# Will this change to a Trainium2 kernel pass its check?

The kernel runs 3 model parts in a row (persimmon, moonl, qwen317) on the 8 cores of one Trainium2 chip. It is written with Tile and Bass and kept as a source tree under src/, which a build step joins into one file. The check builds it, runs it in the instruction-level simulator with the race detector on, and compares the outputs with a reference. The source before the change passes.

## The change

~~~diff
--- a/src/common/attend.py
+++ b/src/common/attend.py
@@ -23,7 +23,7 @@
     def __init__(self, job, view):
         m = job.mem
         self.job, self.view = job, view
-        self.score_banks = Ring([m.banks[0:2], m.banks[2:4]])
+        self.score_pairs, self.score_banks = Ring([m.banks[0:2], m.banks[2:4]]), m.ring(*view.score_banks)
         self.flip_banks, self.mix_bank = m.ring(4, 5), m.banks[6]
         self.out_banks, self.late_banks = m.ring(7), m.ring(7, 0, 1, 2, 3)
         self.third_banks = m.ring(3)
@@ -59,8 +59,9 @@
             yield self.output(self.late_banks)
     def scores(self, u):
         job, pe = self.job, self.job.pe
-        banks = self.score_banks.next()
-        u.pair, u.banks = banks[0].pair, banks if u.keys > 512 else banks[:1]
+        u.banks = self.score_pairs.next() if u.keys > 512 else [self.score_banks.next()]
+        u.pair = u.banks[0].pair
+        u.s = u.pair[:, : u.keys] if u.keys > 512 else u.banks[0].f32[:, : u.keys]
         job.touch(u.pair, job.mem.table16, *self.view.operands[0])
         hold(pe, *(b.free for b in u.banks), *self.view.score_marks(u.tile))
         for start in range(0, u.keys, 512):
@@ -68,14 +69,14 @@
             terms = self.view.score_terms(u.head, u.tile, slice(start, stop))
             for j, (q, k) in enumerate(terms):
                 ends = stop < u.keys and j == len(terms) - 1
-                pe.matmul(u.pair[:, start:stop], q, k, start=j == 0, stop=ends)
-        u.scored = job.P.tick(pe.matmul(u.pair[:, u.keys - 128 : u.keys], job.ident, job.causal, start=False, stop=True))
+                pe.matmul(u.s[:, start:stop], q, k, start=j == 0, stop=ends)
+        u.scored = job.P.tick(pe.matmul(u.s[:, u.keys - 128 : u.keys], job.ident, job.causal, start=False, stop=True))
     def soften(self, u):
         job = self.job
         u.probs, room = self.probs.next(), self.rooms.next()
         top, u.total = room[:, 0:1], room[:, 1:2]
         job.touch(u.pair, self.room, u.probs.t)
-        u.p, s = u.probs.t[:, : u.keys], u.pair[:, : u.keys]
+        u.p, s = u.probs.t[:, : u.keys], u.s
         hold(job.dve, u.scored)
         maxed = job.V.tick(job.dve.tensor_reduce(top, s, AX.X, Op.max, negate=True))
         hold(job.act, maxed, u.probs.free)
--- a/src/moonl/attention.py
+++ b/src/moonl/attention.py
@@ -5,6 +5,7 @@
 class View:
     prefix, heads, chunks, chunks_a_step = "m_", HEADS, 3, 3
     dve_copies = maximum_last = True
+    score_banks = 2, 0, 1
     def __init__(self, job, marks):
         self.job, self.mem, self.marks = job, job.mem, marks
         m = job.mem
--- a/src/persimmon/attention.py
+++ b/src/persimmon/attention.py
@@ -3,6 +3,7 @@
 class View:
     prefix, heads, chunks, chunks_a_step = "p_", HEADS, 4, 1
     dve_copies = False
+    score_banks = 0, 2
     maximum_last = False
     def __init__(self, job):
         self.job, self.mem = job, job.mem
--- a/src/persimmon/middle.py
+++ b/src/persimmon/middle.py
@@ -8,7 +8,7 @@
 def blocks_of(ap, n):
     return ap[:, : BLOCKS * n].rearrange("p (k r) -> p k r", k=BLOCKS)
 def sum_columns(job, group, banks):
-    m, act, dve, tiles = job.mem, job.act, job.dve, GROUPS[group]
+    m, act, tiles = job.mem, job.act, GROUPS[group]
     half, first, width = tiles[0] // 3, RUN * (tiles[0] % 3), RUN * len(tiles) * BLOCKS
     rows, received, res = getattr(m, f"rows{half}"), [getattr(m, f"recv{t}") for t in tiles], getattr(m, f"resP{group}")
     job.touch(rows, res, m.sumsP)
@@ -20,22 +20,25 @@
     hold(act, full)
     for i, bank in enumerate(banks):
         cut = slice(share * i, share * i + share)
-        copied = job.A.tick(act.activation(m.sumsP[:, cut], bank.f32[:, :share], Act.Copy))
-    hold(dve, copied)
-    for i, bank in enumerate(banks):
-        bank.free = job.V.tick(dve.tensor_copy(flat[:, share * i : share * i + share], bank.f32[:, :share]))
-    return copied, bank.free
-def center(job, group, summed, bank):
-    m, act, dve, n, (copied, kept) = job.mem, job.act, job.dve, RUN * len(GROUPS[group]), summed
-    res, sums, centered = getattr(m, f"resP{group}"), blocks_of(m.sumsP, n), blocks_of(m.centeredP, n)
-    job.touch(res, m.sumsP, m.centeredP, m.squaresP, m.scaledP, m.vec_cols, bank.pair)
-    full = totals(job, lambda k: sums[:, k, :], BLOCKS, n, bank, copied)
-    hold(dve, full, kept)
-    mean = over_blocks(bank.f32[:, :n], BLOCKS)
-    bank.free = job.V.tick(dve.scalar_tensor_tensor(centered, mean, -1.0 / WIDTH, res[:], Op.mult, Op.add))
-    hold(act, bank.free)
+        act.activation(m.sumsP[:, cut], bank.f32[:, :share], Act.Copy)
+        bank.free = job.A.tick(act.activation(flat[:, cut], bank.f32[:, :share], Act.Copy))
+    return bank.free
+def mean(job, group, copied, bank):
+    m, n = job.mem, RUN * len(GROUPS[group])
+    sums = blocks_of(m.sumsP, n)
+    job.touch(m.sumsP, m.meansP)
+    hold(job.act, totals(job, lambda k: sums[:, k, :], BLOCKS, n, bank, copied))
+    bank.free = job.A.tick(job.act.activation(m.meansP[:, :n], bank.f32[:, :n], Act.Copy, scale=-1.0 / WIDTH))
+    return bank.free
+def center(job, group, totalled):
+    m, act, dve, n = job.mem, job.act, job.dve, RUN * len(GROUPS[group])
+    res, centered = getattr(m, f"resP{group}"), blocks_of(m.centeredP, n)
+    job.touch(res, m.centeredP, m.squaresP, m.scaledP, m.meansP, m.vec_cols)
+    hold(dve, totalled)
+    last = job.V.tick(dve.tensor_tensor(centered, res[:], over_blocks(m.meansP[:, :n], BLOCKS), Op.add))
+    hold(act, last)
     squared = job.A.tick(act.activation(m.squaresP[:, : BLOCKS * n], m.centeredP[:, : BLOCKS * n], Act.Square))
-    hold(dve, bank.free)
+    hold(dve, last)
     gain = over_rows(all_columns(job, "persimmon_g_m", BLOCKS), n)
     return squared, job.V.tick(dve.tensor_tensor(blocks_of(m.scaledP, n), centered, gain, Op.mult))
 def root(job, group, centered, bank):
--- a/src/persimmon/plan.py
+++ b/src/persimmon/plan.py
@@ -55,6 +55,7 @@
     for name, dtype, at in (("sums", BF16, 162816), ("squares", BF16, 164352), ("centered", F32, 165888), ("scaled", F32, 168960)):
         put(f"{name}P", (128, 768), dtype, at, (1, 4))
     put("rootsP", (128, 48), F32, 172032, (1, 4))
+    put("meansP", (128, 48), F32, 172224, (1, 4))
     for i in range(2):
         put(f"relu{i}", (128, 384), F32, 151552 + 1536 * i, (3, 4))
     attend.place(mem, "p_", 173056, (1, 2))
--- a/src/persimmon/program.py
+++ b/src/persimmon/program.py
@@ -57,12 +57,13 @@
         with job.section():
             summed = middle.sum_columns(job, group, [m.banks[5]])
             advance(steps, 1)
-            centered = middle.center(job, group, summed, m.banks[4])
+            totalled = middle.mean(job, group, summed, m.banks[4])
             advance(steps, 1)
-            rooted = middle.root(job, group, centered, m.banks[5])
+            centered = middle.center(job, group, totalled)
             advance(steps, 1)
+            rooted = middle.root(job, group, centered, m.banks[4])
+            rows = tile(t)
             normed = middle.norm(job, group, rooted)
-            rows = tile(t)
         x.scatter(received[t][:], rows[:])
         x.gather(getattr(m, f"gathered{group}")[:], normed[:])
     with job.section():
@@ -74,7 +75,7 @@
         up.blocks(0, range(0, 4))
         summed = middle.sum_columns(job, 2, m.banks[6:8])
         up.blocks(0, range(4, 5))
-        centered = middle.center(job, 2, summed, m.banks[4])
+        centered = middle.center(job, 2, middle.mean(job, 2, summed, m.banks[4]))
         up.blocks(0, range(5, 6))
         normed = middle.norm(job, 2, middle.root(job, 2, centered, m.banks[5]))
     x.gather(m.gathered2[:, :, :8], normed[:, :8])
~~~

## Review

Nothing has been read yet. The change alters attention score banks, the middle of persimmon and its SBUF plan. What does common/attend.py hold around scores, soften, output and the bank rings before the change?

~~~text
$ cat -n src/common/attend.py | sed -n '1,80p'
1	from concourse import mybir
2	from src.common.arena import BF16, F32
3	from src.common.order import Ring, Slot, hold
4	Op, Act = mybir.AluOpType, mybir.ActivationFunctionType
5	AX = mybir.AxisListType
6	def place(mem, prefix, at, phases):
7	    for i in range(2):
8	        mem.place(f"{prefix}probs{i}", (128, 768), BF16, at + 1536 * i, phases)
9	        mem.place(f"{prefix}probsT{i}", (128, 768), BF16, at + 3072 + 1536 * i, phases)
10	        mem.place(f"{prefix}mixT{i}", (128, 256), BF16, at + 6144 + 512 * i, phases)
11	    mem.place(f"{prefix}soft_room", (128, 8), F32, at + 7168, phases)
12	def advance(steps, n):
13	    for _ in range(n):
14	        assert next(steps) is None
15	def finish(steps):
16	    while (done := next(steps)) is None:
17	        pass
18	    return done
19	class Unit:
20	    def __init__(self, tile, head):
21	        self.tile, self.head, self.keys = tile, head, 128 * (tile + 1)
22	class Attention:
23	    def __init__(self, job, view):
24	        m = job.mem
25	        self.job, self.view = job, view
26	        self.score_banks = Ring([m.banks[0:2], m.banks[2:4]])
27	        self.flip_banks, self.mix_bank = m.ring(4, 5), m.banks[6]
28	        self.out_banks, self.late_banks = m.ring(7), m.ring(7, 0, 1, 2, 3)
29	        self.third_banks = m.ring(3)
30	        pair = lambda name: Ring([Slot(getattr(m, f"{view.prefix}{name}{i}")) for i in range(2)])
31	        self.probs, self.flips, self.mixes = pair("probs"), pair("probsT"), pair("mixT")
32	        self.room = getattr(m, f"{view.prefix}soft_room")
33	        self.rooms = Ring([self.room[:, 2 * i : 2 * i + 2] for i in range(4)])
34	        self.chunks, self.copies = [], []
35	    def tiles(self, tiles, send):
36	        units = [Unit(t, h) for t in tiles for h in range(self.view.heads)]
37	        n = len(units)
38	        last = self.view.maximum_last
39	        for i in range(-2, n + 1):
40	            if i + 2 < n:
41	                self.scores(units[i + 2])
42	            if 0 <= i + 1 < n and not last:
43	                self.soften(units[i + 1])
44	            done = [self.output(self.out_banks)] if len(self.chunks) > 1 and self.view.chunks_a_step > 1 else []
45	            if 0 <= i < n:
46	                self.flip(units[i])
47	            if i >= 1:
48	                self.mix(units[i - 1])
49	            if 0 <= i + 1 < n and last:
50	                self.soften(units[i + 1])
51	            if self.chunks:
52	                done.append(self.output(self.out_banks))
53	            if self.chunks and self.view.chunks_a_step > 2:
54	                done.append(self.output(self.third_banks if i > 3 else self.out_banks))
55	            if i >= 1 and units[i - 1].head == self.view.heads - 1:
56	                self.collect(units[i - 1], send())
57	            yield done[-1] if done else None
58	        while self.chunks:
59	            yield self.output(self.late_banks)
60	    def scores(self, u):
61	        job, pe = self.job, self.job.pe
62	        banks = self.score_banks.next()
63	        u.pair, u.banks = banks[0].pair, banks if u.keys > 512 else banks[:1]
64	        job.touch(u.pair, job.mem.table16, *self.view.operands[0])
65	        hold(pe, *(b.free for b in u.banks), *self.view.score_marks(u.tile))
66	        for start in range(0, u.keys, 512):
67	            stop = min(start + 512, u.keys)
68	            terms = self.view.score_terms(u.head, u.tile, slice(start, stop))
69	            for j, (q, k) in enumerate(terms):
70	                ends = stop < u.keys and j == len(terms) - 1
71	                pe.matmul(u.pair[:, start:stop], q, k, start=j == 0, stop=ends)
72	        u.scored = job.P.tick(pe.matmul(u.pair[:, u.keys - 128 : u.keys], job.ident, job.causal, start=False, stop=True))
73	    def soften(self, u):
74	        job = self.job
75	        u.probs, room = self.probs.next(), self.rooms.next()
76	        top, u.total = room[:, 0:1], room[:, 1:2]
77	        job.touch(u.pair, self.room, u.probs.t)
78	        u.p, s = u.probs.t[:, : u.keys], u.pair[:, : u.keys]
79	        hold(job.dve, u.scored)
80	        maxed = job.V.tick(job.dve.tensor_reduce(top, s, AX.X, Op.max, negate=True))
~~~

Lines 26 and 60 to 72 showed that scores took pairs 0-1 and 2-3 in turn, using the first bank alone up to 512 keys, and waited on free of the banks in u.banks. What do lines 81 to 136 show about who sets free, and about tile slots of u.pair?

~~~text
$ cat -n src/common/attend.py | sed -n '81,136p'
81	        hold(job.act, maxed, u.probs.free)
82	        u.exped = job.A.tick(job.act.activation(u.p, s, Act.Exp, bias=top, accum_out=u.total))
83	        for bank in u.banks:
84	            bank.free = u.exped
85	    def flip(self, u):
86	        job, dve, pe = self.job, self.job.dve, self.job.pe
87	        hold(dve, u.exped)
88	        inverted = job.V.tick(dve.reciprocal(u.total, u.total))
89	        hold(dve, inverted)
90	        ready = job.V.tick(dve.tensor_scalar(u.p, u.p, u.total, None, Op.mult))
91	        u.bank = self.flip_banks.next()
92	        job.touch(u.bank.pair, self.room, u.probs.t, job.mem.table16)
93	        hold(pe, ready, u.bank.free)
94	        for k in range(u.tile + 1):
95	            cut = slice(128 * k, 128 * k + 128)
96	            last = pe.transpose(u.bank.b16[:, cut], u.p[:, cut], job.ident)
97	        u.probs.free = u.turned = job.P.tick(last)
98	    def mix(self, u):
99	        job, pe, view = self.job, self.job.pe, self.view
100	        u.flips = self.flips.next()
101	        job.touch(u.flips.t, self.mix_bank.pair, u.bank.pair, *view.operands[1])
102	        hold(job.dve, u.turned, u.flips.free)
103	        u.bank.free = job.V.tick(job.dve.tensor_copy(u.flips.t[:, : u.keys], u.bank.b16[:, : u.keys]))
104	        hold(pe, u.bank.free, *view.value_marks(u.tile))
105	        if u.head == 0:
106	            hold(pe, self.mix_bank.free)
107	        rows, cols = view.mix_place(u.head)
108	        for k in range(u.tile + 1):
109	            flipped = u.flips.t[:, 128 * k : 128 * k + 128]
110	            last = pe.matmul(self.mix_bank.f32[rows, cols], view.values(u.head, k), flipped, start=k == 0, stop=k == u.tile)
111	        u.flips.free = u.mixed = job.P.tick(last)
112	    def collect(self, u, out):
113	        job, slot = self.job, self.mixes.next()
114	        job.touch(slot.t, self.mix_bank.pair)
115	        hold(job.act, u.mixed, slot.free)
116	        self.mix_bank.free = job.A.tick(job.act.activation(slot.t[:], self.mix_bank.f32[:, :256], Act.Copy))
117	        self.chunks = [(u.tile, slot, self.mix_bank.free, out, n) for n in range(self.view.chunks)]
118	    def output(self, banks):
119	        job, pe, view = self.job, self.job.pe, self.view
120	        tile, slot, mixed, out, n = self.chunks.pop(0)
121	        bank, cut = banks.next(), slice(512 * n, 512 * n + 512)
122	        job.touch(bank.pair, slot.t, out, *view.operands[2])
123	        hold(pe, mixed, bank.free, *view.out_marks)
124	        for k in range(2):
125	            last = pe.matmul(bank.f32, slot.t[:, 128 * k : 128 * k + 128], view.out_weights(k, cut), start=k == 0, stop=k == 1)
126	        slot.free = self.read = job.P.tick(last)
127	        if (banks is self.late_banks or view.dve_copies) and n % 2:
128	            hold(job.dve, slot.free)
129	            bank.free = job.V.tick(job.dve.tensor_copy(out[:, cut], bank.f32))
130	        else:
131	            hold(job.act, slot.free)
132	            bank.free = job.A.tick(job.act.activation(out[:, cut], bank.f32, Act.Copy))
133	        self.copies.append(bank.free)
134	        if n == view.chunks - 1:
135	            copies, self.copies = self.copies, []
136	            return tile, out, copies
~~~

Lines 60 to 72 showed scores waiting on the free mark of each bank in u.banks. What does the persimmon program do in sections around middle, and on which banks?

~~~text
$ cat -n src/persimmon/program.py | sed -n '1,80p'
1	from src.common.attend import advance, finish
2	from src.common.warm import keep
3	from src.persimmon import attention, middle, mlp, tail
4	from src.persimmon.opening import Opening
5	def opening(job, vectors):
6	    m, x, waiting = job.mem, job.exchange, []
7	    def step():
8	        done = next(steps)
9	        if done:
10	            job.result([done[1]], done[2])
11	            waiting.append(done[:2])
12	    with x.block([m.first1[:]], sends=1):
13	        with job.section():
14	            first = Opening(job)
15	        x.gather(m.first1[:], m.firstT1[:])
16	    with job.section():
17	        first.projections(vectors)
18	        steps = attention.begin(job).tiles(range(6), job.send_rows)
19	        advance(steps, 2)
20	        for t in (3, 4, 5):
21	            for i in range(4):
22	                first.quarter(t, i)
23	                step()
24	                if i == 0:
25	                    first.flip(t - 2, 7)
26	                    first.measure(t - 1)
27	                if i == 1:
28	                    first.finish(t - 1)
29	            first.begin(t)
30	        step()
31	        keep(job, job.mem.banks[5], 3)
32	        first.flip(4, 7)
33	        first.measure(5)
34	        step()
35	        keep(job, job.mem.banks[4], 3)
36	        step()
37	        keep(job, job.mem.banks[5], 3)
38	        first.finish(5)
39	        step()
40	        keep(job, job.mem.banks[4], 3)
41	        first.flip(5, 7)
42	        first.close()
43	    return first.own, steps, waiting
44	def attention_and_up(job, own, steps, waiting, begun, raised):
45	    m, x, job.own_marks = job.mem, job.exchange, own
46	    received = m.numbered("recv", range(6))
47	    def tile(t):
48	        _, rows, copies = finish(steps)
49	        job.result([rows], copies)
50	        return rows
51	    for t, rows in waiting:
52	        x.scatter(received[t][:], rows[:])
53	    with job.section():
54	        rows = tile(2)
55	    x.scatter(received[2][:], rows[:])
56	    for group, t in ((0, 3), (1, 4)):
57	        with job.section():
58	            summed = middle.sum_columns(job, group, [m.banks[5]])
59	            advance(steps, 1)
60	            centered = middle.center(job, group, summed, m.banks[4])
61	            advance(steps, 1)
62	            rooted = middle.root(job, group, centered, m.banks[5])
63	            advance(steps, 1)
64	            normed = middle.norm(job, group, rooted)
65	            rows = tile(t)
66	        x.scatter(received[t][:], rows[:])
67	        x.gather(getattr(m, f"gathered{group}")[:], normed[:])
68	    with job.section():
69	        rows = tile(5)
70	    x.scatter(received[5][:], rows[:])
71	    assert next(steps, None) is None
72	    up = mlp.Up(job)
73	    with job.section():
74	        up.blocks(0, range(0, 4))
75	        summed = middle.sum_columns(job, 2, m.banks[6:8])
76	        up.blocks(0, range(4, 5))
77	        centered = middle.center(job, 2, summed, m.banks[4])
78	        up.blocks(0, range(5, 6))
79	        normed = middle.norm(job, 2, middle.root(job, 2, centered, m.banks[5]))
80	    x.gather(m.gathered2[:, :, :8], normed[:, :8])
~~~

Line 84 showed soften setting free to the Exp activation for banks in u.banks; lines 56 to 67 showed middle steps between attention steps. How do middle's functions use banks, marks, sumsP, and rootsP?

~~~text
$ cat -n src/persimmon/middle.py | sed -n '1,56p'
1	from concourse import mybir
2	from src.common.columns import RUN, block_sums, over_blocks, over_rows, roots, totals
3	from src.common.order import hold
4	from src.common.tables import all_columns
5	from src.common.tables import own as own_selection
6	from src.persimmon.config import BLOCKS, EPS, GROUPS, WIDTH
7	Op, Act = mybir.AluOpType, mybir.ActivationFunctionType
8	def blocks_of(ap, n):
9	    return ap[:, : BLOCKS * n].rearrange("p (k r) -> p k r", k=BLOCKS)
10	def sum_columns(job, group, banks):
11	    m, act, dve, tiles = job.mem, job.act, job.dve, GROUPS[group]
12	    half, first, width = tiles[0] // 3, RUN * (tiles[0] % 3), RUN * len(tiles) * BLOCKS
13	    rows, received, res = getattr(m, f"rows{half}"), [getattr(m, f"recv{t}") for t in tiles], getattr(m, f"resP{group}")
14	    job.touch(rows, res, m.sumsP)
15	    hold(job.pe, *job.own_marks[half])
16	    selection = own_selection(job, 48)[:, first : first + RUN * len(tiles)]
17	    full = block_sums(job, received, BLOCKS, banks, (rows, selection))
18	    job.result(received, [full])
19	    flat, share = res[:].rearrange("p k r -> p (k r)"), width // len(banks)
20	    hold(act, full)
21	    for i, bank in enumerate(banks):
22	        cut = slice(share * i, share * i + share)
23	        copied = job.A.tick(act.activation(m.sumsP[:, cut], bank.f32[:, :share], Act.Copy))
24	    hold(dve, copied)
25	    for i, bank in enumerate(banks):
26	        bank.free = job.V.tick(dve.tensor_copy(flat[:, share * i : share * i + share], bank.f32[:, :share]))
27	    return copied, bank.free
28	def center(job, group, summed, bank):
29	    m, act, dve, n, (copied, kept) = job.mem, job.act, job.dve, RUN * len(GROUPS[group]), summed
30	    res, sums, centered = getattr(m, f"resP{group}"), blocks_of(m.sumsP, n), blocks_of(m.centeredP, n)
31	    job.touch(res, m.sumsP, m.centeredP, m.squaresP, m.scaledP, m.vec_cols, bank.pair)
32	    full = totals(job, lambda k: sums[:, k, :], BLOCKS, n, bank, copied)
33	    hold(dve, full, kept)
34	    mean = over_blocks(bank.f32[:, :n], BLOCKS)
35	    bank.free = job.V.tick(dve.scalar_tensor_tensor(centered, mean, -1.0 / WIDTH, res[:], Op.mult, Op.add))
36	    hold(act, bank.free)
37	    squared = job.A.tick(act.activation(m.squaresP[:, : BLOCKS * n], m.centeredP[:, : BLOCKS * n], Act.Square))
38	    hold(dve, bank.free)
39	    gain = over_rows(all_columns(job, "persimmon_g_m", BLOCKS), n)
40	    return squared, job.V.tick(dve.tensor_tensor(blocks_of(m.scaledP, n), centered, gain, Op.mult))
41	def root(job, group, centered, bank):
42	    m, n, (squared, scaled) = job.mem, RUN * len(GROUPS[group]), centered
43	    squares = blocks_of(m.squaresP, n)
44	    job.touch(m.squaresP, m.rootsP)
45	    return scaled, roots(job, lambda k: squares[:, k, :], BLOCKS, m.rootsP[:, :n], bank, 1.0 / WIDTH, EPS, squared)
46	def norm(job, group, rooted):
47	    m, dve, V, n, out = job.mem, job.dve, job.V, RUN * len(GROUPS[group]), getattr(job.mem, f"flipped{group}")
48	    scaled = blocks_of(m.scaledP, n)
49	    job.touch(m.scaledP, m.rootsP, m.vec_cols)
50	    hold(dve, *rooted)
51	    last = V.tick(dve.tensor_tensor(scaled, scaled, over_blocks(m.rootsP[:, :n], BLOCKS), Op.mult))
52	    hold(dve, last)
53	    bias = over_rows(all_columns(job, "persimmon_b_m", BLOCKS), n)
54	    normed = V.tick(dve.tensor_tensor(out[:], scaled, bias, Op.add))
55	    job.result([out], [normed])
56	    return out
~~~

In common/columns.py, which holds and touches do totals, block_sums and roots carry on the bank?

~~~text
$ cat -n src/common/columns.py | sed -n '1,43p'
1	from src.common.norms import inverse_root
2	from src.common.order import hold
3	from src.common.tables import adder
4	RUN = 16
5	def sums(job, tiles, blocks, bank):
6	    pe, pick, n = job.pe, adder(job, 0, RUN), len(tiles) * blocks
7	    job.touch(job.mem.table16, bank.pair)
8	    hold(pe, bank.free)
9	    for at in range(n):
10	        tile, k = tiles[at // blocks], at % blocks
11	        out = bank.f32[:, RUN * at : RUN * at + RUN]
12	        last = pe.matmul(out, tile[:, 128 * k : 128 * k + 128], pick, start=at == 0, stop=at == n - 1)
13	    return job.P.tick(last)
14	def block_sums(job, tiles, blocks, banks, base=None):
15	    pe, pick, n, share = job.pe, adder(job, 0, RUN), RUN * len(tiles), blocks // len(banks)
16	    job.touch(job.mem.table16, *(b.pair for b in banks))
17	    hold(pe, *(b.free for b in banks))
18	    place = lambda k: (banks[k // share].f32, n * (k % share))
19	    for k in range(blocks if base else 0):
20	        out, at = place(k)
21	        pe.matmul(out[:, at : at + n], base[0][:, 128 * k : 128 * k + 128], base[1], start=k % share == 0, stop=False)
22	    for k in range(blocks):
23	        out, at = place(k)
24	        for j, tile in enumerate(tiles):
25	            first, ends = not base and k % share == j == 0, k % share == share - 1 and j == len(tiles) - 1
26	            cut = slice(at + RUN * j, at + RUN * j + RUN)
27	            last = pe.matmul(out[:, cut], tile[:, 128 * k : 128 * k + 128], pick, start=first, stop=ends)
28	    return job.P.tick(last)
29	def totals(job, parts, blocks, n, bank, ready):
30	    pe = job.pe
31	    job.touch(job.mem.ones, bank.pair)
32	    hold(pe, ready, job.ones_ready, bank.free)
33	    for k in range(blocks):
34	        last = pe.matmul(bank.f32[:, :n], job.mem.ones[:], parts(k), start=k == 0, stop=k == blocks - 1)
35	    return job.P.tick(last)
36	def roots(job, squares, blocks, out, bank, scale, eps, squared):
37	    n = out.shape[-1]
38	    bank.free = inverse_root(job, out, bank.f32[:, :n], scale, eps, totals(job, squares, blocks, n, bank, squared))
39	    return bank.free
40	def over_rows(columns, n):
41	    return columns.unsqueeze(2).broadcast_to([128, columns.shape[-1], n])
42	def over_blocks(rows, blocks):
43	    return rows.unsqueeze(1).broadcast_to([128, blocks, rows.shape[-1]])
~~~

The diff changes sum_columns and center, adds mean, and moves a call of root from bank 5 to bank 4. Which lines of src/ call Attention, View, sum_columns, center, root, or the pieces of common/attend.py by name?

~~~text
$ grep -rnE 'Attention\(|View|sum_columns|center\(|root\(|attend\b|u\.pair|\.scores\(|soften|sumsP|resP|squaresP|centeredP|scaledP|meansP' src
src/ending.py:5:from src.qwen317 import attend, enter, finish, prepare, project
src/ending.py:24:        summed = middle.sum_columns(job, 1, m.banks[6])
src/ending.py:26:        rooted = middle.root(job, summed, m.banks[4])
src/ending.py:38:        summed = middle.sum_columns(job, 2, m.banks[6])
src/ending.py:43:        rooted = middle.root(job, summed, m.banks[7])
src/ending.py:67:        attend.turn(job, flip_bank)
src/ending.py:74:        scored = attend.scores(job, m.banks[5])
src/ending.py:75:        softened = attend.soften(job, m.banks[5], scored)
src/ending.py:76:        divided = attend.divide(job, softened)
src/ending.py:79:        attend.flip_weights(job, flip_bank, divided)
src/ending.py:82:        mixed = attend.values(job, m.banks[5])
src/handover.py:1:from src.common.attend import advance
src/qwen317/project.py:26:    scaled = inverse_root(job, m.stats3[:, 4:6], m.stats3[:, 2:4], 1.0 / HEAD, EPS, squared)
src/qwen317/enter.py:40:    bank.free = scaled = inverse_root(job, s(1), bank.f32[:ROWS, 0:1], 1.0 / WIDTH, EPS, job.P.tick(last))
src/qwen317/attend.py:29:def soften(job, bank, scored):
src/qwen317/attend.py:45:def divide(job, softened):
src/qwen317/attend.py:48:    hold(dve, softened, job.inverse3)
src/moonl/plan.py:3:from src.common import attend
src/moonl/plan.py:43:    attend.place(mem, "m_", 173056, (8, 8))
src/moonl/enter.py:39:    scaled = inverse_root(job, room[:n, 3:4], room[:n, 2:3], 1.0 / LATENT, EPS, squared)
src/moonl/attention.py:2:from src.common.attend import Attention
src/moonl/attention.py:5:class View:
src/moonl/attention.py:36:    return Attention(job, View(job, marks))
src/moonl/middle.py:10:def sum_columns(job, group, bank):
src/moonl/middle.py:33:def root(job, summed, bank):
src/moonl/program.py:1:from src.common.attend import advance, finish
src/moonl/program.py:18:        summed = middle.sum_columns(job, 0, m.banks[0])
src/moonl/program.py:22:        own = middle.norm(job, middle.root(job, summed, m.banks[4]))
src/common/columns.py:38:    bank.free = inverse_root(job, out, bank.f32[:, :n], scale, eps, totals(job, squares, blocks, n, bank, squared))
src/common/attend.py:41:                self.scores(units[i + 2])
src/common/attend.py:43:                self.soften(units[i + 1])
src/common/attend.py:50:                self.soften(units[i + 1])
src/common/attend.py:63:        u.pair, u.banks = banks[0].pair, banks if u.keys > 512 else banks[:1]
src/common/attend.py:64:        job.touch(u.pair, job.mem.table16, *self.view.operands[0])
src/common/attend.py:71:                pe.matmul(u.pair[:, start:stop], q, k, start=j == 0, stop=ends)
src/common/attend.py:72:        u.scored = job.P.tick(pe.matmul(u.pair[:, u.keys - 128 : u.keys], job.ident, job.causal, start=False, stop=True))
src/common/attend.py:73:    def soften(self, u):
src/common/attend.py:77:        job.touch(u.pair, self.room, u.probs.t)
src/common/attend.py:78:        u.p, s = u.probs.t[:, : u.keys], u.pair[:, : u.keys]
src/common/norms.py:9:def inverse_root(job, out, src, scale, eps, ready, first=0):
(75 lines in all)
~~~

In attend.py, scores of unit i+2 come before soften of unit i+1 sets free. In which tile order does moonl/program.py run its units?

~~~text
$ cat -n src/moonl/program.py | sed -n '1,27p'
1	from src.common.attend import advance, finish
2	from src.moonl import middle
3	from src.moonl.config import ORDER, WIDTH
4	def attention_and_middle(job, steps):
5	    m, x = job.mem, job.exchange
6	    def scatter(t, rows):
7	        x.scatter(getattr(m, f"recv{t}")[:, :WIDTH], rows[:, :WIDTH])
8	    def traced():
9	        _, rows, copies = finish(steps)
10	        job.result([rows], copies)
11	        return rows
12	    for t in ORDER[:3]:
13	        with job.section():
14	            rows = traced()
15	        scatter(t, rows)
16	    with job.section():
17	        advance(steps, 1)
18	        summed = middle.sum_columns(job, 0, m.banks[0])
19	        rows = traced()
20	    scatter(ORDER[3], rows)
21	    with job.section():
22	        own = middle.norm(job, middle.root(job, summed, m.banks[4]))
23	    x.gather(m.group0[:], own[:])
24	    with job.section():
25	        rows = traced()
26	    scatter(ORDER[4], rows)
27	    assert next(steps, None) is None
~~~

The diff's lines of moonl/attention.py give chunks 3 and maximum_last True but not the tile order. Where does handover.py start moonl attention, with which tiles, and what do bank users around it leave in free?

~~~text
$ cat -n src/handover.py | sed -n '1,80p'
1	from src.common.attend import advance
2	from src.moonl import attention, enter, project
3	from src.moonl.config import ORDER
4	from src.persimmon import mlp, tail
5	from src.qwen317 import plan as qwen317_plan
6	def enter_half(job, half):
7	    m = job.mem
8	    marks = [tail.columns_out(job, tiles, m.banks[6 + i]) for i, tiles in enumerate((((0, 1), (2,)), ((3, 4),))[half])]
9	    job.xT_marks[half] = marks[-1]
10	    return enter.square(job, half, marks[-1], "moonl_g_a")
11	def first_half(job, banks):
12	    m, x = job.mem, job.exchange
13	    for t in range(5):
14	        out = job.send_rows()
15	        with job.section():
16	            if t == 3:
17	                project.widen_angles(job)
18	                attention.silence_copy(job)
19	            wait = job.up_ready, *job.wdn_marks
20	            if t == 4:
21	                copies, _ = mlp.down(job, t, out, banks, wait, range(2))
22	                squared = enter_half(job, 0)
23	                copies += mlp.down(job, t, out, banks, wait, range(2, 4))[0]
24	            else:
25	                copies, _ = mlp.down(job, t, out, banks, wait)
26	            job.result([out], copies)
27	        x.scatter(getattr(m, f"recv{t}")[:], out[:])
28	    with job.section():
29	        own, normed = enter.norm(job, 0, squared, m.banks[5])
30	    x.gather(m.tokens0[:], own[:])
31	    return own, normed
32	def second_half(job, banks, own, normed):
33	    m, x, out = job.mem, job.exchange, job.send_rows()
34	    projection = project.Projection(job)
35	    with job.section():
36	        copies, _ = mlp.down(job, 5, out, banks, (), range(1))
37	        ready = enter.latent(job, 0, own, normed, m.banks[6])
38	        copies += mlp.down(job, 5, out, banks, (), range(1, 3))[0]
39	        lat = enter.flip_latent(job, 0, ready, m.banks[7])
40	        job.touch(out)
41	    x.gather(m.latent0[:], lat[:])
42	    with job.section():
43	        squared = enter_half(job, 1)
44	        rest, lowered = mlp.down(job, 5, out, banks, (), range(3, 4))
45	        job.result([out], [*copies, *rest])
46	    x.scatter(m.recv5[:], out[:])
47	    with job.section():
48	        own, normed = enter.norm(job, 1, squared, m.banks[5])
49	    x.gather(m.tokens1[:], own[:])
50	    with job.section():
51	        project.turn_tables(job, m.banks[4], [lowered])
52	        projection.arrange(0)
53	        ready = enter.latent(job, 1, own, normed, m.banks[6])
54	        qwen317_plan.load_keys(job, range(2), [job.P.last()])
55	        asked = projection.queries(0)
56	        job.result([m.tokens0], [asked])
57	        lat = enter.flip_latent(job, 1, ready, m.banks[7])
58	    x.gather(m.latent1[:], lat[:])
59	    return projection
60	def down_and_entry(job):
61	    m, x, banks, pages = job.mem, job.exchange, job.mem.ring(0, 1, 2, 3), tail.pages(job)
62	    job.xT_marks, job.normed_mark, job.latn_read = [None, None], None, None
63	    job.kcache_marks = [None] * 4
64	    projection = second_half(job, banks, *first_half(job, banks))
65	    steps = attention.begin(job, projection.marks).tiles(ORDER, job.send_rows)
66	    with job.section():
67	        projection.keys_values(0)
68	        advance(steps, 2)
69	        last = tail.columns_out(job, (5,), m.banks[4])
70	        tail.rows_out(job, 0, job.xT_marks[0], [m.banks[5], m.banks[7]])
71	        job.rows1_marks = tail.rows_out(job, 1, last, [m.banks[6], m.banks[4]])
72	    for i in (0, 2, 4):
73	        x.to_first(pages[i : i + 2], i)
74	    with job.section():
75	        advance(steps, 2)
76	        projection.banks, projection.swap_banks = m.ring(0, 1, 7), m.ring(4)
77	        projection.arrange(1)
78	        asked = projection.queries(1)
79	        job.result([m.tokens1], [asked])
80	        projection.keys_values(1)
~~~

Unit.keys is 128 times tile plus 1 at attend.py line 21, so tiles 4 and 5 take pairs. What are HEADS, GROUPS and where do tiles( calls stand, over all of src/?

~~~text
$ grep -rnE 'HEADS|GROUPS|\.tiles\(|advance\(|finish\(' src
src/handover.py:65:    steps = attention.begin(job, projection.marks).tiles(ORDER, job.send_rows)
src/handover.py:68:        advance(steps, 2)
src/handover.py:75:        advance(steps, 2)
src/moonl/config.py:2:HEADS, PLAIN, TURNED, VALUE = 2, 128, 64, 128
src/moonl/config.py:7:GROUPS = ((0, 1), (4,), (3, 2))
src/moonl/mlp.py:4:from src.moonl.config import BLOCKS, GROUPS, HIDDEN_BLOCKS, PLACES, WIDTH
src/moonl/mlp.py:13:        tokens, tiles = getattr(m, f"group{group}"), GROUPS[group]
src/moonl/project.py:4:from src.moonl.config import BLOCKS, HALVES, HEADS, LATENT_BLOCKS, PLAIN, SCALE, TILES, TURNED
src/moonl/project.py:27:    for h in range(HEADS):
src/moonl/project.py:62:        for h in range(HEADS):
src/moonl/project.py:78:        for h in range(HEADS):
src/moonl/project.py:105:        for h in range(HEADS):
src/moonl/project.py:111:        values = m.wlift[:].rearrange("p k (h e) -> p k h e", h=HEADS)
src/moonl/attention.py:4:from src.moonl.config import HEADS, VALUE
src/moonl/attention.py:6:    prefix, heads, chunks, chunks_a_step = "m_", HEADS, 3, 3
src/moonl/middle.py:6:from src.moonl.config import BLOCKS, EPS, GROUPS, WIDTH, places
src/moonl/middle.py:11:    m, act, dve, V, tiles = job.mem, job.act, job.dve, job.V, GROUPS[group]
src/moonl/middle.py:35:    m, n = job.mem, len(GROUPS[group])
src/moonl/middle.py:42:    m, n = job.mem, len(GROUPS[group])
src/moonl/program.py:9:        _, rows, copies = finish(steps)
src/moonl/program.py:17:        advance(steps, 1)
src/common/attend.py:12:def advance(steps, n):
src/common/attend.py:15:def finish(steps):
src/persimmon/config.py:2:HEADS, HEAD, TURN = 4, 64, 16
src/persimmon/config.py:3:COLS = HEADS * HEAD
src/persimmon/config.py:6:GROUPS = ((0, 1), (2,), (3, 4, 5))
src/persimmon/tail.py:5:from src.persimmon.config import BLOCKS, GROUPS, TILES
src/persimmon/tail.py:10:    for g, tiles in enumerate(GROUPS):
src/persimmon/tail.py:17:    group = next(g for g in range(len(GROUPS)) if tiles[0] in GROUPS[g])
src/persimmon/tail.py:19:    res, at = getattr(m, f"resP{group}"), RUN * (tiles[0] - GROUPS[group][0])
src/persimmon/opening.py:68:    def finish(self, t):
src/persimmon/opening.py:69:        self.rotation.finish(self.sets[t])
src/persimmon/opening.py:88:        self.finish(0)
src/persimmon/opening.py:95:        self.finish(1)
src/persimmon/mlp.py:4:from src.persimmon.config import BLOCKS, GROUPS, HIDDEN_BLOCKS, WIDTH
src/persimmon/mlp.py:13:        out = bank.f32[:, : 128 * len(GROUPS[group])]
src/persimmon/mlp.py:22:        tiles, width = GROUPS[group], 128 * len(GROUPS[group])
src/persimmon/attention.py:2:from src.persimmon.config import HEAD, HEADS
src/persimmon/attention.py:4:    prefix, heads, chunks, chunks_a_step = "p_", HEADS, 4, 1
src/persimmon/middle.py:6:from src.persimmon.config import BLOCKS, EPS, GROUPS, WIDTH
(53 lines in all)
~~~

handover.py line 65 runs ORDER and line 76 gives projection banks 0, 1 and 7; moonl heads are 2. What is ORDER, so that each unit's bank in the ring 2, 0, 1 and in the pairs can be listed?

~~~text
$ cat -n src/moonl/config.py | sed -n '1,17p'
1	TOKENS, TILES, WIDTH, BLOCKS = 640, 5, 1536, 12
2	HEADS, PLAIN, TURNED, VALUE = 2, 128, 64, 128
3	LATENT, LATENT_BLOCKS = 384, 3
4	HIDDEN_BLOCKS = 4
5	HALVES = ((0, 1, 2), (3, 4))
6	ORDER = (0, 1, 4, 3, 2)
7	GROUPS = ((0, 1), (4,), (3, 2))
8	PLACES = {0: 0, 1: 1, 3: 2, 2: 3, 4: 4}
9	RETURNED = ((0, 1), (4,), (2,), (3,))
10	EPS = 1e-6
11	SCALE = 0.093819419
12	def rows(half):
13	    return 16 * len(HALVES[half])
14	def places(tiles):
15	    at = [PLACES[t] for t in tiles]
16	    step = at[1] - at[0] if len(at) > 1 else 1
17	    return slice(at[0], at[-1] + 1, step)
~~~

ORDER is 0, 1, 4, 3, 2, so units 0 to 3 get banks 2, 0, 1, 2, units 4 and 5 the pairs, units 6 to 9 banks 0, 1, 2, 0. Handover then shares 0 and 1 with projections. Which banks and free marks does moonl/project.py use?

~~~text
$ cat -n src/moonl/project.py | sed -n '40,119p'
40	        job.touch(bank.pair)
41	        hold(pe, bank.free)
42	        for k in range(blocks):
43	            last = pe.matmul(bank.f32[:, :width], weights(k), source(k), start=k == 0, stop=k == blocks - 1)
44	        return bank, job.P.tick(last)
45	    def note(self, name, half, mark):
46	        for t in HALVES[half]:
47	            self.marks[name][t] = mark
48	    def queries(self, half):
49	        job, m, pe, dve, act, V = self.job, self.job.mem, self.job.pe, self.job.dve, self.job.act, self.job.V
50	        tokens, tiles = getattr(m, f"tokens{half}"), HALVES[half]
51	        width, part = 128 * len(tiles), slice(tiles[0], tiles[-1] + 1)
52	        source = lambda k: tokens[:, :, k, :]
53	        by_core = lambda ap: ap.rearrange("p (r t i) -> p r t i", r=8, t=len(tiles))
54	        by_tile = lambda ap: ap.rearrange("p t (r i) -> p r t i", r=8)
55	        job.touch(m.wq2, m.qnT, m.qrz, m.table16, m.turn2_0, m.turn2_1, m.qraw, m.qt, m.qx)
56	        hold(pe, *job.wq2_marks)
57	        raw = m.qraw[:, :width]
58	        bank, full = self.columns(half, lambda k: m.wq2[:, k, 256:], BLOCKS, source)
59	        hold(act, full, self.turned)
60	        dst = by_tile(raw.rearrange("p (t c) -> p t c", t=len(tiles)))
61	        bank.free = copied = job.A.tick(act.activation(dst, by_core(bank.f32[:, :width]), Act.Copy))
62	        for h in range(HEADS):
63	            bank, full = self.columns(half, lambda k: m.wq2[:, k, PLAIN * h : PLAIN * h + PLAIN], BLOCKS, source)
64	            hold(act, full)
65	            dst = by_tile(m.qnT[:, h, part, :])
66	            bank.free = job.A.tick(act.activation(dst, by_core(bank.f32[:, :width]), Act.Copy, scale=SCALE))
67	            self.note("qn", half, bank.free)
68	        swapped = self.swap_banks.next()
69	        job.touch(swapped.pair)
70	        hold(pe, copied, swapped.free)
71	        done = job.P.tick(pe.matmul(swapped.f32[:, :width], swap(job), raw, start=True, stop=True))
72	        flat = lambda t: t[:, part, :].rearrange("p t c -> p (t c)")
73	        hold(dve, copied, job.turn2_ready)
74	        dve.tensor_tensor(m.qt[:, :width], raw, flat(m.turn2_0), Op.mult)
75	        hold(dve, done)
76	        swapped.free = V.tick(dve.tensor_tensor(m.qx[:, :width], swapped.f32[:, :width], flat(m.turn2_1), Op.mult))
77	        hold(dve, swapped.free)
78	        for h in range(HEADS):
79	            rows = slice(TURNED * h, TURNED * h + TURNED)
80	            dst = m.qrz[rows, h, part, :].rearrange("p t c -> p (t c)")
81	            self.turned = V.tick(dve.tensor_tensor(dst, m.qt[rows, :width], m.qx[rows, :width], Op.add))
82	        self.note("qr", half, self.turned)
83	        return full
84	    def arrange(self, half):
85	        job, m, tiles, marks = self.job, self.job.mem, HALVES[half], []
86	        latent, part = getattr(m, f"latent{half}"), slice(tiles[0], tiles[-1] + 1)
87	        job.touch(m.krT, m.latp)
88	        by_tile = lambda ap: ap.rearrange("p t (r i) -> p r t i", r=8)
89	        for k in range(LATENT_BLOCKS + 1):
90	            dst = m.latp[:, k, part, :] if k < LATENT_BLOCKS else m.krT[:, part, :]
91	            src = latent[:, :, k, :].rearrange("p r (t i) -> p r t i", i=16)
92	            if k % 2:
93	                marks.append(job.A.tick(job.act.activation(by_tile(dst), src, Act.Copy)))
94	            else:
95	                marks.append(job.V.tick(job.dve.tensor_copy(by_tile(dst), src)))
96	        self.moved = marks[:LATENT_BLOCKS]
97	        self.note("kr", half, marks[-1])
98	        job.result([latent], marks[-2:])
99	    def keys_values(self, half):
100	        job, m, pe, dve, act, tiles = self.job, self.job.mem, self.job.pe, self.job.dve, self.job.act, HALVES[half]
101	        part, width = slice(tiles[0], tiles[-1] + 1), 128 * len(tiles)
102	        job.touch(m.wlift, m.knT, m.v2, m.latp)
103	        hold(pe, job.wlift_mark, *self.moved)
104	        source = lambda k: m.latp[:, k, part, :].rearrange("p t c -> p (t c)")
105	        for h in range(HEADS):
106	            bank, full = self.columns(half, lambda k: m.wlift[:, k, 256 * h : 256 * h + PLAIN], LATENT_BLOCKS, source)
107	            hold(act, full)
108	            dst = m.knT[:, h, part, :].rearrange("p t c -> p (t c)")
109	            bank.free = job.A.tick(act.activation(dst, bank.f32[:, :width], Act.Copy))
110	            self.note("kn", half, bank.free)
111	        values = m.wlift[:].rearrange("p k (h e) -> p k h e", h=HEADS)
112	        for t in tiles:
113	            bank = self.banks.next()
114	            job.touch(bank.pair)
115	            hold(pe, bank.free)
116	            for k in range(LATENT_BLOCKS):
117	                last = pe.matmul(bank.f32[:, :256], m.latp[:, k, t, :], values[:, k, :, PLAIN:], start=k == 0, stop=k == LATENT_BLOCKS - 1)
118	            full = job.P.tick(last)
119	            hold(dve, full)
~~~

Handover lines 66 to 80 move projections onto banks 0, 1 and 7 after unit 3 is scored on bank 2. In moonl/middle.py, does sum_columns wait on free of bank 0, where unit 9 now lies?

~~~text
$ cat -n src/moonl/middle.py | sed -n '1,45p'
1	from concourse import mybir
2	from src.common.columns import over_rows, roots, sums
3	from src.common.fold import fold
4	from src.common.order import hold
5	from src.common.tables import all_columns
6	from src.moonl.config import BLOCKS, EPS, GROUPS, WIDTH, places
7	Op, Act = mybir.AluOpType, mybir.ActivationFunctionType
8	def flat(ap):
9	    return ap.rearrange("p t k i -> p (t k i)")
10	def sum_columns(job, group, bank):
11	    m, act, dve, V, tiles = job.mem, job.act, job.dve, job.V, GROUPS[group]
12	    at, n = places(tiles), len(tiles)
13	    received = [getattr(m, f"recv{t}") for t in tiles]
14	    full = sums(job, received, BLOCKS, bank)
15	    job.result(received, [full])
16	    res = m.resT[:, at]
17	    width = 16 * BLOCKS * n
18	    job.touch(*(getattr(m, f"yP{t // 3}") for t in tiles), m.resT, m.squaresT, m.scaledT, m.vec_cols)
19	    hold(dve, full, *job.xT_marks)
20	    for j, t in enumerate(tiles):
21	        x = getattr(m, f"yP{t // 3}")[:, :BLOCKS, 16 * (t % 3) : 16 * (t % 3) + 16]
22	        part = bank.f32[:, 192 * j : 192 * j + 192].rearrange("p (k i) -> p k i", k=BLOCKS)
23	        bank.free = summed = V.tick(dve.tensor_tensor(m.resT[:, at.start + j], part, x, Op.add))
24	    hold(act, summed, job.normed_mark)
25	    squared = job.A.tick(act.activation(m.squaresT[:, :width], flat(res), Act.Square))
26	    hold(dve, summed)
27	    gain = over_rows(all_columns(job, "moonl_g_m", BLOCKS), 16)
28	    for j in range(n):
29	        part = slice(192 * j, 192 * j + 192)
30	        out = m.scaledT[:, part].rearrange("p (k i) -> p k i", k=BLOCKS)
31	        scaled = V.tick(dve.tensor_tensor(out, m.resT[:, at.start + j], gain, Op.mult))
32	    return group, squared, scaled
33	def root(job, summed, bank):
34	    group, squared, scaled = summed
35	    m, n = job.mem, len(GROUPS[group])
36	    job.touch(m.squaresT, m.rootsT)
37	    squares = m.squaresT[:, : 192 * n].rearrange("p (t k i) -> p k t i", t=n, k=BLOCKS)
38	    out = m.rootsT[:, : 16 * n]
39	    return group, scaled, roots(job, lambda k: squares[:, k], BLOCKS, out, bank, 1.0 / WIDTH, EPS, squared)
40	def norm(job, rooted):
41	    group, scaled, ready = rooted
42	    m, n = job.mem, len(GROUPS[group])
43	    own = getattr(m, f"owngroup{group}")
44	    job.touch(m.scaledT, m.rootsT)
45	    hold(job.dve, scaled, ready)
~~~

The hazards of score banks, flip bank parity, act writing resP and meansP placement were worked through with these lines. Lines 120 and 121 of moonl/project.py were not read. Does the check on the changed kernel agree?

## Verdict

1. The change separates short score banks from pairs, gives moonl ring 2, 0, 1, copies resP on act, and adds meansP.
2. The heaviest risk is scores of unit i+2 reusing the bank of unit i+1, whose soften has not yet set free. ORDER 0, 1, 4, 3, 2 with two heads gives banks 2, 0, 1, 2, pairs 0-1 and 2-3, then 0, 1, 2, 0. No neighbours share a bank. Persimmon keeps its old sequence, because 16 short units are even.
3. After four advances in handover, unit 3 waits on bank 2, while projections take 0, 1 and 7 and swap bank 4, and wait on bank.free. Line 18 of moonl/program.py uses bank 0 after soften of unit 9 was emitted; columns.sums waits on it.
4. Flip banks: sum_columns on 5 and mean and root on 4 fall after units 16, 17 and 19, and after 20, 21 and 23, so the pending flip bank is the other one.
5. resP on act: center on dve waits for the mean's act tick, after both copies.
6. meansP ends at 172224 + 192 = 172416, before 173056. Rewrites follow hold(act, last) in center.
7. The holds in the lines read name earlier emitted instructions. Copy with scale is already used. Lines 120 and 121 of project.py, likely setting bank.free, stay open with little weight.

Forecast: passes.

## The check

~~~text
tile_stack_persimmon_moonl_qwen317.py: 44 modules, 2395 lines
Relative error of output 0 in the simulator: 3.547e-03
Relative error of output 1 in the simulator: 4.986e-03
Relative error of output 2 in the simulator: 5.137e-03
1 passed
~~~

## What the pass rests on

The changed kernel passed, with output errors of 3.547e-03 to 5.137e-03, so the answer holds. The ring order of moonl decides which bank the unsoftened unit 3 holds while unit 4 is scored on pair 0-1. What does the check print when the order starts at bank 0?

The order 2, 0, 1 puts unit 3 on bank 2, away from banks 0, 1 and 7 of the projections and from pair 0-1 of unit 4. With 0, 1, 2, unit 3 lies on bank 0. Its soften is emitted after scores of unit 4, so the free mark on which those scores wait does not cover unit 3. The PE writes of unit 4 should then race with the dve maximum or the act Exp of unit 3; the projections likely overwrite the scores before that.

~~~diff
--- a/src/moonl/attention.py
+++ b/src/moonl/attention.py
@@ -5,7 +5,7 @@
 class View:
     prefix, heads, chunks, chunks_a_step = "m_", HEADS, 3, 3
     dve_copies = maximum_last = True
-    score_banks = 2, 0, 1
+    score_banks = 0, 1, 2
     def __init__(self, job, marks):
         self.job, self.mem, self.marks = job, job.mem, marks
         m = job.mem
~~~

Data race: the race detector likely reports a RaceCondition on PSUM pair0, between a PE matmul of the scores of unit 4 and the dve tensor_reduce or act Exp of unit 3.

~~~text
tile_stack_persimmon_moonl_qwen317.py: 44 modules, 2395 lines
E   concourse.bass_interp.WorkerRaceCondition: Worker process crashed during simulation: 1 (exit code 1), 2 (exit code 1), 3 (exit code 1), 4 (exit code 1), 5 (exit code 1), 6 (exit code 1), 7 (exit code 1), 8 (exit code 1)
E   Worker 1 raised bass_rust.PsumBankConflict: PSUM bank conflict (core 0): DVE READ(pair0) and the earlier PE WRITE(pair0) both use PSUM bank 0, partitions 0-31, and nothing orders them: the earlier instruction is PE instruction #1718 and engine DVE is only synchronized with PE instructions through #1716. Two engines may not access one 2048-byte PSUM bank within the same 32-partition quadrant at the same time, reads included and whether or not their bytes overlap (here partitions 0-127 on PE and 0-127 on DVE): the bank is one single-ported RAM per partition and the hardware does not arbitrate. On trn2 the NEFF runs to completion and NRT reports TRAINIUM_NC_ERROR_TYPE_PSUM_COLLISION (NRT_EXEC_COMPLETED_WITH_ERR, code 1004), a colliding read can return corrupted data and a colliding Activation or DVE write is mostly dropped; measured for every pairing of a PE write, an Activation read or write and a DVE read or write in one block, clean across quadrants and across banks. Order the two with a semaphore wait, or put them on different banks. (neuron-cc's scheduler fences such pairs, in 
E   Prior Instruction I-4372 :  PE Matmult out=[dt.float32@pair0_set:[[1024, 128], [1, 512]]] in=[dt.bfloat16@timed_kernel/krT_193_set:[[640, 128], [1, 512]], dt.bfloat16@timed_kernel/qrz_231_set+512:[[1280, 128], [1, 128]]] start_tensor_calc=False stop_tensor_calc=True tile_size=(128, 128) tile_position=(0, 0)  layer=timed_kernel
E   Current Instruction I-4385 : DVE TensorReduce out=[dt.float32@timed_kernel/m_soft_room_217_set+6:[[8, 128], [1, 1]]] in=[dt.float32@pair0_set:[[1024, 128], [1, 256]]] op=AluOpType.max axis=AxisListType.X negate=True  update:S[dve_count]++1 layer=timed_kernel
E   Prior WRITE AP: PhysicalAccessPattern(ap=[[1024, 128], [1, 512]], offset=0, dtype=dt.float32, dynamic_ap_info=None, memref='pair0', memsetref='pair0_set', shape_register=None, bass_ap=None)
E   Current READ AP: PhysicalAccessPattern(ap=[[1024, 128], [1, 256]], offset=0, dtype=dt.float32, dynamic_ap_info=None, memref='pair0', memsetref='pair0_set', shape_register=None, bass_ap=None)
E   Prior Instruction Traceback:
E     File "test_sim_stack_persimmon_moonl_qwen317.py", line 1161, in test_tile_stack_persimmon_moonl_qwen317
E       _rtest()
E     File "test_sim_stack_persimmon_moonl_qwen317.py", line 867, in test_tile_stack_persimmon_moonl_qwen317
E       _ret = tile_stack_persimmon_moonl_qwen317_kernel(tc, ins, outs)
E     File "src/main.py:9, in tile_stack_persimmon_moonl_qwen317_kernel
E       schedule__run(common_job__Job(tc, ins, outs))
E     File "src/schedule.py:27, in schedule__run
E       moonl_program__attention_and_middle(job, steps)
E     File "src/moonl/program.py:14, in moonl_program__attention_and_middle
E       rows = traced()
E     File "src/moonl/program.py:9, in traced
E       _, rows, copies = common_attend__finish(steps)
E     File "src/common/attend.py:16, in common_attend__finish
E       while (done := next(steps)) is None:
E     File "src/common/attend.py:41, in tiles
E       self.scores(units[i + 2])
E     File "src/common/attend.py:72, in scores
E       pe.matmul(u.s[:, start:stop], q, k, start=j == 0, stop=ends)
E   Current Instruction Traceback:
E     File "test_sim_stack_persimmon_moonl_qwen317.py", line 1161, in test_tile_stack_persimmon_moonl_qwen317
E       _rtest()
E     File "test_sim_stack_persimmon_moonl_qwen317.py", line 867, in test_tile_stack_persimmon_moonl_qwen317
E       _ret = tile_stack_persimmon_moonl_qwen317_kernel(tc, ins, outs)
E     File "src/main.py:9, in tile_stack_persimmon_moonl_qwen317_kernel
E       schedule__run(common_job__Job(tc, ins, outs))
E     File "src/schedule.py:27, in schedule__run
E       moonl_program__attention_and_middle(job, steps)
E     File "src/moonl/program.py:14, in moonl_program__attention_and_middle
E       rows = traced()
E     File "src/moonl/program.py:9, in traced
E       _, rows, copies = common_attend__finish(steps)
E     File "src/common/attend.py:16, in common_attend__finish
E       while (done := next(steps)) is None:
...
E       self.soften(units[i + 1])
E     File "src/common/attend.py:81, in soften
E       maxed = job.V.tick(job.dve.tensor_reduce(top, s, common_attend__AX.X, common_attend__Op.max, negate=True))
E   (The other workers' errors are in this exception's `raised`, and on stderr.)
1 failed
~~~

## Why

In src/common/attend.py, scores of unit i+2 are emitted before soften of unit i+1 sets bank.free, so that mark does not yet cover unit i+1. Under ORDER 0, 1, 4, 3, 2, the ring 2, 0, 1 in src/moonl/attention.py leaves unit 3 on bank 2 while unit 4 takes banks 0 and 1 of pair0. With the ring 0, 1, 2 the run failed: the DVE TensorReduce of soften met an unordered PE write from scores in bank 0. The runs do not isolate the resP, meansP or flip-bank changes.

The try's forecast guessed RaceCondition; worker 1 raised PsumBankConflict.

In the versions that passed, the moonl unit being scored took no bank from the unit still awaiting its soften; in the failed one, unit 4 took bank 0 from unit 3.

Read before the verdict: src/common/attend.py:1-80, src/common/attend.py:81-136, src/persimmon/program.py:1-80, src/persimmon/middle.py:1-56, src/common/columns.py:1-43, src/moonl/program.py:1-27, src/handover.py:1-80, src/moonl/config.py:1-17, src/moonl/project.py:40-119, src/moonl/middle.py:1-45.
